# Will this change to a Trainium2 kernel pass its check?

The kernel runs 3 model parts in a row (bertb, ebf, cerebras) on the 8 cores of one Trainium2 chip. It is written with Tile and Bass and kept as a source tree under src/, which a build step joins into one file. The check builds it, runs it in the instruction-level simulator with the race detector on, and compares the outputs with a reference. The source before the change passes.

## The change

~~~diff
--- a/src/bertb/load.py
+++ b/src/bertb/load.py
@@ -10,8 +10,13 @@
 def projections(p):
     for name in ("k", "q", "v"):
         w, src = p.new("bertb.w" + name), p.ins["bertb_w_" + name][:, :].rearrange("(c k) n -> k c n", k=PARTS)
-        p.sp.dma_start(out=w[:, :, 0:64], in_=src[:, :, bass.ds(p.pid * 64, 64)])
-        p.sp.dma_start(out=w[:, :, 64:128], in_=src[:, :, bass.ds(p.pair * 64 + 512, 64)])
+        p.queue.dma_start(out=w[:, :, 0:64], in_=src[:, :, bass.ds(p.pid * 64, 64)])
+        p.queue.dma_start(out=w[:, :, 64:128], in_=src[:, :, bass.ds(p.pair * 64 + 512, 64)])
+def output_projection(p):
+    wo, src = p.new("bertb.wo"), p.ins["bertb_w_o"]
+    p.sp.dma_start(out=wo[0:64, :, :], in_=src[0:512, :].rearrange("(r d) n -> d r n", d=64))
+    for odd in range(2):
+        p.sp.dma_start(out=wo[64:128, odd::2, :], in_=src[512:768, :].rearrange("(r d) n -> d r n", d=64))
 def residuals(p):
     for part, lo in ((MAIN, SPLIT), (HEAD, 0)):
         p.sp.dma_start(out=p.new("bertb.x_" + part.name)[:], in_=p.ins["bertb_x"][bass.ds(p.pid * part.rows + lo, part.rows), :])
--- a/src/bertb/mix.py
+++ b/src/bertb/mix.py
@@ -5,12 +5,12 @@
     return exchange.Round(p, [p.new("bertb.mixT_" + part.name)[:] for part in (MAIN, HEAD)]).open()
 def send(p, r, part):
     r.all_to_all(p.get("bertb.stage_" + part.name)[:], "R p (S t) -> S p R t", t=part.rows)
-def project(p, bank, stream, part, wide):
+def project(p, bank, part, wide):
     name, n, mixT = part.name, part.rows, p.get("bertb.mixT_" + part.name)
     ps = wide.next([1024], parts=n)
     terms = [(p.get("ident")[:n, :n], p.get("bertb.x_" + name)[:]), bank.term(p, "b_o", n)]
-    wo = [stream.take(f"bertb.wo{i}") for i in range(2)]
-    rows(p, ps, terms + [(mixT[:, r, :], wo[r // 4][:, r % 4, :]) for r in range(8)], D)
+    wo = p.get("bertb.wo")
+    rows(p, ps, terms + [(mixT[:, r, :], wo[:, r, :]) for r in range(8)], D)
     return ps
 def normal(p, part, ps):
     norm.normal_rows(p, p.new("bertb.z_" + part.name), ps, part.rows)
--- a/src/bertb/plan.py
+++ b/src/bertb/plan.py
@@ -25,17 +25,9 @@
     for name in ("b_o", "b_down", "g_m", "b_m"):
         bank.add(name, "bertb_" + name, 0, D)
     return bank
-def wo_source(half):
-    def source(p):
-        src, r0 = p.ins["bertb_w_o"], 4 * half
-        out = [((slice(0, 64), slice(None), slice(None)), src[r0 * 64 : (r0 + 4) * 64, :].rearrange("(r d) n -> d r n", d=64))]
-        shared = src[512 + r0 * 32 : 512 + r0 * 32 + 128, :].rearrange("(r d) n -> d r n", d=64)
-        return out + [((slice(64, 128), slice(odd, 4, 2), slice(None)), shared) for odd in range(2)]
-    return source
 def loads():
-    out = [Load(f"bertb.wo{i}", [4, D], wo_source(i)) for i in range(2)]
-    out += [Load("bertb.up", [KC * FF], packed_source("bertb_w_up", 4), slots=4)]
-    return out + [Load(f"bertb.down{i}", [KC, D], rows_source("bertb_w_down", i * KC, KC)) for i in range(4)]
+    up = Load("bertb.up", [KC * FF], packed_source("bertb_w_up", 4), slots=4)
+    return [up] + [Load(f"bertb.down{i}", [KC, D], rows_source("bertb_w_down", i * KC, KC)) for i in range(4)]
 def bufs():
     b = []
     def add(key, free, first, last, dtype=BF16, **kw):
@@ -46,6 +38,7 @@
         add(name, [KC, 128], "b.load", "b.qkv")
     for name in ("qT", "kA", "kB"):
         add(name, [TOKENS], "b.load", "b.attn")
+    add("wo", [8, D], "b.load", "b.mix")
     add("qB", [TOKENS // 2], "b.qkv", "b.attn")
     add("v", [QT, 128], "b.qkv", "b.attn")
     add("p", [TOKENS], "b.attn", "b.attn", slots=3)
--- a/src/cerebras/attention.py
+++ b/src/cerebras/attention.py
@@ -5,17 +5,24 @@
 def emit(p, cols, ring):
     qT, kT, v, stage = (p.get("cerebras.qT"), p.get("cerebras.kT"), p.get("cerebras.v"), p.new("cerebras.stage"))
     causal, shared = p.get("cerebras.causal"), p.get("cerebras.causal_b")
-    units = [(qT[:, 0, t * PARTS : (t + 1) * PARTS], 0, causal[:, t, :], [(4 * t, None)]) for t in range(QT)]
-    units.append((p.get("cerebras.qB")[:], 1, shared[:], [(0, constants.EVEN), (4, constants.ODD)]))
-    for q, head, mask, places in units:
-        s, probs, pT, scratch, mix = (ring.next([TOKENS]), p.new("cerebras.p"), p.new("cerebras.pT"), p.new("cerebras.s"), p.new("cerebras.mix"))
-        p.pe.matmul(s[:], lhsT=q, rhs=kT[:, head, :], start=True, stop=True)
-        total = exp_rows_biased(p, probs[:], s[:], mask, scratch[:], PARTS, scratch[:])
-        transpose_probs(p, ring, probs, pT[:], PARTS, PARTS, range(QT), "dve")
-        o = ring.next([PARTS])
+    units = [(p.get("cerebras.qB")[:], 1, shared[:], [(0, constants.EVEN), (4, constants.ODD)])]
+    units += [(qT[:, 0, t * PARTS : (t + 1) * PARTS], 0, causal[:, t, :], [(4 * t, None)]) for t in range(QT)]
+    probs, totals, scores = ([], [], [])
+    for q, head, mask, _ in units:
+        scores.append(ring.next([TOKENS]))
+        p.pe.matmul(scores[-1][:], lhsT=q, rhs=kT[:, head, :], start=True, stop=True)
+    for (q, head, mask, _), s in zip(units, scores):
+        probs.append(p.new("cerebras.p"))
+        totals.append(exp_rows_biased(p, probs[-1][:], s[:], mask, PARTS))
+    outs = []
+    for (q, head, mask, _), x in zip(units, probs):
+        pT, o = p.new("cerebras.pT"), ring.next([PARTS])
+        transpose_probs(p, ring, x, pT[:], PARTS, PARTS, range(QT), "dve")
         weighted_rows(p, o[:], lambda i: pT[:, i, :], lambda i: v[:, i, head * 128 : (head + 1) * 128], QT)
+        outs.append(o)
+    for (q, head, mask, places), o, total in zip(units, outs, totals):
+        mix, oT = p.new("cerebras.mix"), ring.next([PARTS], BF16)
         p.dve.tensor_scalar(out=mix[:], in0=o[:], scalar1=inverse(p, total, PARTS), scalar2=None, op0=ALU.mult)
-        oT = ring.next([PARTS], BF16)
         p.pe.transpose(oT[:], mix[:], p.get("ident")[:])
         for at, keep in places:
             put(p, stage[:, at : at + 4, head, :], oT[:].rearrange("p (s t) -> p s t", t=OWN), cols.col(p, f"v{head}"), keep)
--- a/src/cerebras/plan.py
+++ b/src/cerebras/plan.py
@@ -65,7 +65,6 @@
         add(name, [2, TOKENS], "qkv", "attn")
     add("qB", [PARTS], "qkv", "attn")
     add("v", [QT, 256], "qkv", "attn")
-    add("s", [TOKENS], "attn", "attn", F32, slots=3)
     add("p", [TOKENS], "attn", "attn", slots=3)
     add("pT", [QT, PARTS], "attn", "attn", slots=3)
     add("mix", [PARTS], "attn", "attn", slots=3)
--- a/src/common/constants.py
+++ b/src/common/constants.py
@@ -28,7 +28,7 @@
     p.pool.memset(p.new("neg_half")[:], -0.5)
 def load_masks(p):
     table = p.nc.inline_tensor(mask_table(), name="core_masks")
-    p.sp.dma_start(out=p.new("masks")[:], in_=table[bass.ds(p.pid, 1), :, :].rearrange("a p c -> (a p) c"))
+    p.queue.dma_start(out=p.new("masks")[:], in_=table[bass.ds(p.pid, 1), :, :].rearrange("a p c -> (a p) c"))
 def mask(p, column, lo=0, hi=PARTS, n=1):
     return p.get("masks")[lo:hi, column : column + n]
 
--- a/src/common/program.py
+++ b/src/common/program.py
@@ -6,9 +6,9 @@
         self.flip = 0
     def stage(self, name):
         self.arena.now = name
-    def read_index(self):
-        self.pid = self.sp.partition_id()
-        self.pair = self.nc.s_assert_within(self.pid >> 1, 0, 3)
+    def read_index(self, engine):
+        pid = engine.partition_id()
+        self.pid, self.pair, self.queue = pid, self.nc.s_assert_within(pid >> 1, 0, 3), engine
     def evac_engine(self):
         self.flip ^= 1
         return "dve" if self.flip else "act"
--- a/src/common/softmax.py
+++ b/src/common/softmax.py
@@ -1,9 +1,9 @@
 from src.common.types import ALU, AF, BF16, F32, PARTS
-def exp_rows_biased(p, probs, scores, bias, scratch, rows, flat):
+def exp_rows_biased(p, probs, scores, bias, rows):
     top = p.small.tile([PARTS, 1], F32, name="top")
-    p.dve.tensor_tensor_reduce(out=scratch, in0=scores, in1=bias, op0=ALU.add, op1=ALU.min, scale=-1.0, scalar=1e30, accum_out=top[:rows, :])
+    p.dve.tensor_tensor_reduce(out=scores, in0=scores, in1=bias, op0=ALU.add, op1=ALU.min, scale=-1.0, scalar=1e30, accum_out=top[:rows, :])
     total = p.small.tile([PARTS, 1], F32, name="total")
-    p.act.activation(probs, flat, AF.Exp, bias=top[:rows, :], scale=-1.0, accum_out=total[:rows, :])
+    p.act.activation(probs, scores, AF.Exp, bias=top[:rows, :], scale=-1.0, accum_out=total[:rows, :])
     return total[:rows, :]
 def inverse(p, total, rows):
     inv = p.small.tile([PARTS, 1], F32, name="inv")
--- /dev/null
+++ b/src/common/warm.py
@@ -0,0 +1,5 @@
+def warm(p, n, bank):
+    ps, moving = p.arena.banks(bank, [512], name="warm"), p.get("ident")[:].unsqueeze(1).to_broadcast([128, 4, 128])
+    for _ in range(n):
+        p.pe.matmul(ps[:].rearrange("p (a b) -> p a b", a=4), lhsT=p.get("ident")[:], rhs=moving, start=True, stop=True)
+
--- a/src/ebf/attention.py
+++ b/src/ebf/attention.py
@@ -22,10 +22,10 @@
     c, pos = h // 2, stream.take(f"ebf.pos{h // 6}")
     q, k_all = p.get("ebf.qO" if h % 2 else "ebf.qE"), p.get("ebf.k_all")[:].rearrange("p r (c t) -> p r c t", t=OWN)
     halves = lambda x: x.rearrange("p (i t) -> p i t", i=2)
-    s, probs, scratch = ring.next([2, 512], parts=COLS), p.new("ebf.p"), p.new("ebf.s")
+    s, probs = ring.next([2, 512], parts=COLS), p.new("ebf.p")
     for i in range(2):
         p.pe.matmul(s[:, i, :HALF], lhsT=q[:, c, :], rhs=k_all[:, 4 * i : 4 * i + 4, c, :], start=True, stop=True)
-    total = exp_rows_biased(p, probs[:], s[:, :, :HALF], halves(pos[:, h % 6, :]), halves(scratch[:]), COLS, scratch[:])
+    total = exp_rows_biased(p, halves(probs[:]), s[:, :, :HALF], halves(pos[:, h % 6, :]), COLS)
     if h % 6 == 5:
         stream.done(f"ebf.pos{h // 6}")
     return probs, total
--- a/src/ebf/plan.py
+++ b/src/ebf/plan.py
@@ -22,8 +22,8 @@
 def loads():
     out = [Load("ebf." + key, [KC * D], packed_source("ebf_w_" + key[1])) for key in ("wk", "wv", "wq")]
     out += [Load(f"ebf.in{2 - i}", [KC, FF], packed_cols_source("ebf_w_in", (1 - i) * FF, FF), slots=2) for i in range(2)]
-    out += [Load(f"ebf.out{i}", [KC, D], rows_source("ebf_w_out", i * KC, KC)) for i in range(2)]
-    out += [Load(f"ebf.pos{i}", [HEADS // 2, TOKENS], position_source(i), parts=COLS) for i in range(2)]
+    pos = [Load(f"ebf.pos{i}", [HEADS // 2, TOKENS], position_source(i), parts=COLS) for i in range(2)]
+    out += pos[:1] + [Load(f"ebf.out{i}", [KC, D], rows_source("ebf_w_out", i * KC, KC)) for i in range(2)] + pos[1:]
     half = lambda i: Load(f"ebf.merge{i}", [KC, D], rows_source("ebf_w_merge", i * KC, KC))
     out += [half(1), Load("ebf.wo", [KC * D], packed_source("ebf_w_o")), half(0)]
     out += [Load("ebf.mup", [KC * FF], packed_source("ebf_w_mup", 2), slots=2)]
@@ -41,7 +41,7 @@
         return out + [(rows(HALO + OWN, COLS), view(0, HALO)[:, :, bass.ds(before, TOKENS)])]
     return source
 def taps():
-    cols = Columns("taps", "b.load", "b.qkv", "e.attn")
+    cols = Columns("taps", "b.load", "b.mix", "b.ffn")
     cols.add("taps", TAPS * FC, matrix("ebf_taps"))
     cols.add("merge_taps", MERGE_TAPS * FC, matrix("ebf_merge_taps"))
     return cols
@@ -49,19 +49,19 @@
     b = []
     def add(key, free, first, last, dtype=BF16, **kw):
         b.append(Buf("ebf." + key, free, dtype, first, last, **kw))
-    add("diag", [TAPS * FC, 128], "b.attn", "e.attn")
-    add("merge_diag", [MERGE_TAPS * FC, 128], "b.attn", "e.merge")
+    add("diag", [TAPS * FC, 128], "b.ffn", "e.attn")
+    add("merge_diag", [MERGE_TAPS * FC, 128], "b.ffn", "e.merge")
     add("z", [D], "e.front", "e.front", parts=OWN)
     add("ends", [2, KC, HALO], "e.front", "e.front")
-    add("edges", [8, 2 * KC * HALO], "b.ffn", "e.kv")
+    add("edges", [8, 2 * KC * HALO], "e.front", "e.kv")
     add("pick", [2, KC * HALO, 8], "e.kv", "e.kv", F32)
     add("halo", [2, KC * HALO], "e.kv", "e.kv", F32)
     add("hA", [KC, COLS], "e.front", "e.kv")
     add("hG", [KC, COLS], "e.front", "e.gate")
     add("k_own", [KC, OWN], "e.kv", "e.kv")
     add("v_own", [D], "e.kv", "e.kv", parts=OWN)
-    add("k_all", [8, KC * OWN], "b.ffn", "e.attn")
-    add("v_all", [8, D], "b.ffn", "e.attn", parts=OWN)
+    add("k_all", [8, KC * OWN], "e.front", "e.attn")
+    add("v_all", [8, D], "e.front", "e.attn", parts=OWN)
     add("qE", [KC, COLS], "b.attn", "e.attn")
     add("qO", [KC, COLS], "b.attn", "e.attn")
     add("gate", [FC, COLS], "e.gate", "e.attn")
@@ -70,7 +70,6 @@
     add("gated", [FC, NEAR], "e.attn", "e.attn")
     add("pair", [FC, NEAR], "e.attn", "e.merge")
     add("merged", [FC, OWN], "e.attn", "e.merge")
-    add("s", [TOKENS], "e.attn", "e.attn", F32, parts=COLS, slots=2)
     add("p", [TOKENS], "e.attn", "e.attn", parts=COLS, slots=2)
     add("pT", [8, COLS], "e.attn", "e.attn", parts=OWN, slots=2)
     add("mix", [D], "e.attn", "e.merge", parts=COLS)
--- a/src/schedule.py
+++ b/src/schedule.py
@@ -23,6 +23,8 @@
 from src.common.program import Program
 from src.common.stream import Stream
 from src.common.types import BF16
+from src.common.warm import warm
+from src.common.weave import Filler
 from src.common.weave import run as run_all
 from src.common.weave import weave
 from src.ebf import attention as ebf_attention
@@ -68,27 +70,28 @@
             cerebras(p, stream, cols[2], banks[2], narrow, spreads[1])
 def load(p, stream, cols, banks, taps):
     bertb_load.inputs(p)
-    p.read_index()
+    p.read_index(p.act)
     bertb_load.projections(p)
+    cols[0].load(p, p.act)
+    constants.load_masks(p)
     constants.emit(p)
     bertb_qkv.clear(p)
+    warm(p, 8, 5)
+    bertb_load.output_projection(p)
+    stream.start()
+    p.read_index(p.sp)
     taps.load(p, p.pool)
-    cols[0].load(p, p.sp)
-    constants.load_masks(p)
-    stream.start()
-    bertb_load.residuals(p)
     for b in banks:
         b.emit(p, p.pool)
     cols[1].load(p, p.pool)
     cols[2].load(p, p.sp)
+    bertb_load.residuals(p)
 def bertb(p, stream, cols, bank, taps, narrow, wide):
     p.stage("b.qkv")
     bertb_qkv.emit(p, cols[0], narrow)
-    taps.turn(p, 7)
     p.stage("b.attn")
     r, lanes = bertb_mix.open_round(p), Lanes(p, "bertb")
     ebf_front.clear_queries(p)
-    ebf_front.diagonals(p, taps, "ebf.diag", "taps", TAPS * FC, FC)
     for part in PARTS_HERE:
         p.new("bertb.mix_" + part.name)
         p.new("bertb.stage_" + part.name)
@@ -96,34 +99,37 @@
     bertb_mix.send(p, r, MAIN)
     bertb_mix.send(p, r, HEAD)
     r.close()
-    ebf_front.diagonals(p, taps, "ebf.merge_diag", "merge_taps", MERGE_TAPS * FC, FC)
     p.stage("b.mix")
     bertb_qkv.spread_norm_rows(p, bank, narrow)
-    cols[1].turn(p, 3)
-    cols[2].turn(p, 3)
-    bertb_mix.normal(p, MAIN, bertb_mix.project(p, bank, stream, MAIN, wide))
-    rows = bertb_mix.project(p, bank, stream, HEAD, wide)
-    stream.done("bertb.wo0", "bertb.wo1")
+    for c in (taps, cols[1], cols[2]):
+        c.turn(p, 3)
+    bertb_mix.normal(p, MAIN, bertb_mix.project(p, bank, MAIN, wide))
+    rows = bertb_mix.project(p, bank, HEAD, wide)
     bertb_mix.turn(p, cols[0], MAIN, narrow)
     bertb_mix.normal(p, HEAD, rows)
     p.stage("b.ffn")
+    ebf_front.diagonals(p, taps, "ebf.diag", "taps", TAPS * FC, FC)
     run_all(bertb_ffn.up(p, cols[0], stream, MAIN, narrow))
     bertb_mix.turn(p, cols[0], HEAD, narrow)
+    run_all(bertb_ffn.up(p, cols[0], stream, HEAD, narrow))
+    stream.done("bertb.up")
+    stream.hold()
     run_all(bertb_ffn.down_main(p, bank, stream, wide))
+    ebf_front.diagonals(p, taps, "ebf.merge_diag", "merge_taps", MERGE_TAPS * FC, FC)
 def ebf(p, stream, all_cols, banks, narrow, wide, spread):
     cols, bank = all_cols[1], banks[1]
+    p.stage("e.front")
     y0 = [bertb_out.tensor(p, part) for part in PARTS_HERE]
     r = ebf_kv.open_round(p, bertb_out.places(*y0))
     spread.emit(p, p.nc.inline_tensor(cerebras_tables.average(64), name="average64"))
-    p.stage("e.front")
     ebf_front.normal(p)
-    run_all(bertb_ffn.up(p, all_cols[0], stream, HEAD, narrow))
-    stream.done("bertb.up")
-    stream.hold()
-    ebf_front.own(p, r, cols, narrow)
+    head = Filler(bertb_ffn.down_head(p, banks[0], stream, BankRing(p.arena, [2, 3], "h"), spread))
+    head.some(22)
+    few = BankRing(p.arena, [0, 1], "k")
+    ebf_front.own(p, r, cols, few)
     p.stage("e.kv")
-    arrived = ebf_kv.emit(p, r, cols, bank, stream, wide, narrow)
-    run_all(bertb_ffn.down_head(p, banks[0], stream, narrow, spread))
+    arrived = ebf_kv.emit(p, r, cols, bank, stream, wide, few)
+    head.rest()
     stream.done(*(f"bertb.down{i}" for i in range(4)))
     ebf_front.halo(p, cols)
     ebf_gate.queries(p, cols, stream, narrow)
@@ -140,7 +146,6 @@
     cerebras_tables.consts(p)
     ebf_merge.finish(p, cols, stream, BankRing(p.arena, [2, 3, 4, 5], "m"))
     bertb_out.store(p, *y0)
-    stream.hold()
     p.stage("e.mlp")
     ebf_mlp.emit(p, cols, bank, stream, wide, narrow)
 def cerebras(p, stream, cols, bank, narrow, spread):
@@ -148,17 +153,20 @@
     y1_rows = ebf_out.rows(p)
     r = cerebras_front.open_round(p, y1_rows)
     spread.emit(p, p.nc.inline_tensor(cerebras_tables.average(32), name="average32"))
-    stream.resume(cerebras_front.emit(p, r, narrow))
+    cerebras_front.emit(p, r, narrow)
+    warm(p, 20, 7)
     cerebras_front.spread(p, cols)
     p.stage("c.qkv")
+    cerebras_qkv.emit(p, cols, stream, narrow)
     ebf_out.send(p, r)
-    cerebras_qkv.emit(p, cols, stream, narrow)
     cerebras_front.residual(p, y1_rows)
     p.stage("c.attn")
     cerebras_attention.emit(p, cols, narrow)
     cerebras_mix.send(p, r)
+    warm(p, 16, 7)
     p.stage("c.mix")
     cerebras_mix.emit(p, r, cols, bank, stream, narrow, spread)
+    warm(p, 16, 7)
     p.stage("c.ffn")
     ebf_out.store(p, y1_rows)
     cerebras_ffn.emit(p, r, cols, stream, BankRing(p.arena, [0, 1], "f"))
~~~

## Review

Nothing has been printed yet besides the change itself. The first question is which files make up src/, so that the schedule, which the change touches, and the files on memory and weight streaming can be opened in order.

~~~text
$ wc -l src/*
    1 src/NAME
  117 src/bertb/attention.py
   13 src/bertb/config.py
   44 src/bertb/ffn.py
   22 src/bertb/load.py
   20 src/bertb/mix.py
   13 src/bertb/out.py
   68 src/bertb/plan.py
   57 src/bertb/qkv.py
  206 src/build.py
   26 src/cerebras/attention.py
    8 src/cerebras/config.py
   25 src/cerebras/ffn.py
   23 src/cerebras/front.py
   28 src/cerebras/mix.py
    7 src/cerebras/out.py
   84 src/cerebras/plan.py
   22 src/cerebras/qkv.py
   22 src/cerebras/tables.py
   82 src/common/arena.py
   19 src/common/blocked.py
   57 src/common/columns.py
   33 src/common/constants.py
   20 src/common/exchange.py
   38 src/common/lanes.py
   41 src/common/linear.py
   39 src/common/norm.py
    4 src/common/order.py
   14 src/common/program.py
   21 src/common/rowbank.py
   22 src/common/softmax.py
   72 src/common/stream.py
   12 src/common/types.py
   19 src/common/weave.py
   35 src/ebf/attention.py
    8 src/ebf/config.py
   38 src/ebf/front.py
   77 src/ebf/gate.py
   20 src/ebf/kv.py
   27 src/ebf/merge.py
   20 src/ebf/mlp.py
    8 src/ebf/out.py
   82 src/ebf/plan.py
    5 src/main.py
  168 src/schedule.py
 1787 total
~~~

The listing answered the question: memory sits in src/common/arena.py, weight streaming in src/common/stream.py. The question now is how src/common/arena.py places buffers and banks.

~~~text
$ cat -n src/common/arena.py | sed -n '1,80p'
1	import random
2	from src.common.types import BANK, F32, PARTS, width
3	SBUF_BYTES = 192 * 1024 - 512
4	class Buf:
5	    def __init__(self, key, free, dtype, first, last, parts=PARTS, slots=1, at=None):
6	        self.key, self.free, self.dtype, self.parts, self.slots, self.at = key, list(free), dtype, parts, slots, at
7	        self.first, self.last = first, last
8	        size = width(dtype)
9	        for n in free:
10	            size *= n
11	        self.slot_bytes = -(-size // 32) * 32
12	        self.bytes = self.slot_bytes * slots
13	class Arena:
14	    def __init__(self, tc, stages, bufs):
15	        self.tc, self.order = tc, {name: i for i, name in enumerate(stages)}
16	        self.bufs, self.turn, self.live, self.now = {}, {}, {}, stages[0]
17	        for b in bufs:
18	            assert b.key not in self.bufs, b.key
19	            self.bufs[b.key] = b
20	        self._place()
21	    def _life(self, b):
22	        return self.order[b.first], self.order[b.last]
23	    def _place(self):
24	        todo = [b for b in self.bufs.values() if b.at is None]
25	        rng, span = random.Random(1), lambda b: self._life(b)[1] - self._life(b)[0] + 1
26	        for attempt in range(400):
27	            wobble = {b.key: rng.uniform(1 - attempt / 400, 1 + attempt / 400) for b in todo}
28	            steps = 2 + attempt % 6
29	            order = sorted(todo, key=lambda b: (-span(b) // steps, -b.bytes * wobble[b.key]))
30	            spot = self._first_fit(order)
31	            if spot:
32	                for b in todo:
33	                    b.at = spot[b.key]
34	                return
35	        load = {s: sum(b.bytes for b in self.bufs.values() if self._life(b)[0] <= i <= self._life(b)[1]) for s, i in self.order.items()}
36	        raise AssertionError(f"no room in {SBUF_BYTES} bytes; bytes in use by stage: {load}")
37	    def _first_fit(self, order):
38	        placed = [(*self._life(b), b.at, b.at + b.bytes) for b in self.bufs.values() if b.at is not None]
39	        spot = {}
40	        for b in order:
41	            s, e = self._life(b)
42	            assert s <= e, b.key
43	            at = 0
44	            for lo, hi in sorted((lo, hi) for first, last, lo, hi in placed if first <= e and s <= last):
45	                if at + b.bytes <= lo:
46	                    break
47	                at = max(at, hi)
48	            if at + b.bytes > SBUF_BYTES:
49	                return None
50	            spot[b.key] = at
51	            placed.append((s, e, at, at + b.bytes))
52	        return spot
53	    def table(self):
54	        rows = sorted((b for b in self.bufs.values() if b.at is not None), key=lambda b: (self._life(b)[0], b.at))
55	        return "\n".join(f"{b.key:24s} {b.at:7d} +{b.bytes:6d} {b.first}..{b.last}" for b in rows)
56	    def open(self, sbuf, psum):
57	        self.sbuf, self.psum = sbuf, psum
58	    def new(self, key):
59	        b = self.bufs[key]
60	        first, last = self._life(b)
61	        assert first <= self.order[self.now] <= last, f"{key} is planned for {b.first}..{b.last}, not for {self.now}"
62	        turn = self.turn[key] = (self.turn.get(key, -1) + 1) % b.slots
63	        name = key.replace(".", "_")
64	        t = self.sbuf.tile([b.parts, *b.free], b.dtype, name=f"{name}_{turn}", offset=b.at + turn * b.slot_bytes)
65	        self.live[key] = t
66	        return t
67	    def get(self, key):
68	        assert self.order[self.now] <= self._life(self.bufs[key])[1], f"{key} is used in {self.now}, after its last stage"
69	        return self.live[key]
70	    def banks(self, bank, free, dtype=F32, parts=PARTS, name="ps"):
71	        size = width(dtype)
72	        for n in free:
73	            size *= n
74	        assert bank * BANK + size <= 8 * BANK, (name, bank, free)
75	        return self.psum.tile([parts, *free], dtype, name=f"{name}_b{bank}", offset=bank * BANK)
76	class BankRing:
77	    def __init__(self, arena, banks, name):
78	        self.arena, self.list, self.name, self.n = arena, list(banks), name, 0
79	    def next(self, free, dtype=F32, parts=PARTS):
80	        bank = self.list[self.n % len(self.list)]
~~~

The listing showed src/common/stream.py with 72 lines. The question is how start, hold, resume, take and done order the loads and which queue carries them.

~~~text
$ cat -n src/common/stream.py | sed -n '1,72p'
1	from src.common import order
2	from src.common.arena import Buf
3	from src.common.types import BF16, PARTS
4	SLOT = 9216
5	SLOTS = 11
6	UNDER_WAY = 3
7	class Load:
8	    def __init__(self, key, shape, source, parts=PARTS, slots=1):
9	        self.key, self.shape, self.source, self.parts, self.slots = key, list(shape), source, parts, slots
10	class Stream:
11	    def __init__(self, p, loads):
12	        self.p, self.loads, self.tiles, self.next, self.held = p, loads, {}, 0, False
13	        self.sems = [p.tc.alloc_semaphore(f"stream{i}") for i in range(UNDER_WAY)]
14	        self.at, self.oldest, self.over = self._positions(), 0, set()
15	    def _positions(self):
16	        out, n = {}, 0
17	        for load in self.loads:
18	            if n % SLOTS + load.slots > SLOTS:
19	                n += SLOTS - n % SLOTS
20	            out[load.key] = n
21	            n += load.slots
22	        assert len(out) == len(self.loads)
23	        return out
24	    @staticmethod
25	    def bufs(first, last):
26	        return [Buf("ring", [SLOT // 2], BF16, first, last, slots=SLOTS, at=0)]
27	    def start(self):
28	        self._fill()
29	    def _fill(self, after=None):
30	        while self.next < len(self.loads):
31	            load = self.loads[self.next]
32	            used = self.at[self.loads[self.oldest].key] if self.oldest < self.next else self.at[load.key]
33	            if self.at[load.key] + load.slots - used > SLOTS:
34	                return
35	            section = self._issue(load)
36	            if after is not None:
37	                order.behind(self.p, section, after.ins)
38	    def _issue(self, load):
39	        p, sem = self.p, self.sems[self.next % len(self.sems)]
40	        self.next += 1
41	        at = p.arena.bufs["ring"].at + self.at[load.key] % SLOTS * SLOT
42	        tile = self.tiles[load.key] = p.arena.sbuf.tile([load.parts, *load.shape], BF16, name=load.key.replace(".", "_"), offset=at)
43	        pieces = load.source(p)
44	        with p.tc.tile_critical(name="load_" + load.key, done={(sem, 16 * len(pieces)): [tile[:]]}) as section:
45	            for part, src in pieces:
46	                p.sp.dma_start(out=tile[part], in_=src).then_inc(sem, 16)
47	        return section
48	    def take(self, key):
49	        assert key in self.tiles, f"{key} is not under way yet"
50	        return self.tiles[key]
51	    def done(self, *keys):
52	        self.over |= set(keys)
53	        while self.oldest < self.next and self.loads[self.oldest].key in self.over:
54	            self.oldest += 1
55	        if not self.held:
56	            self._fill()
57	    def hold(self):
58	        self.held = True
59	    def resume(self, after=None):
60	        self.held = False
61	        self._fill(after)
62	ALL = (slice(None),) * 3
63	def rows_source(name, lo, n):
64	    return lambda p: [(ALL, p.ins[name][lo * PARTS : (lo + n) * PARTS, :].rearrange("(c k) n -> k c n", k=PARTS))]
65	def packed_source(name, pieces=1):
66	    def source(p):
67	        src = p.ins[name][:, :].rearrange("(k c) n -> k (c n)", k=PARTS)
68	        n = src.shape[1] // pieces
69	        return [((slice(None), slice(i * n, (i + 1) * n)), src[:, i * n : (i + 1) * n]) for i in range(pieces)]
70	    return source
71	def packed_cols_source(name, lo, n):
72	    return lambda p: [(ALL, p.ins[name][:, lo : lo + n].rearrange("(k c) n -> k c n", k=PARTS))]
~~~

Arena lines 21-52 place each buffer without a fixed address by stage life and size, in an order that a seeded random factor varies, and stream lines 13-47 reuse three semaphores by load number, with wait values of 16 times the pieces; a moved load shifts that number. The question is what src/schedule.py builds.

~~~text
$ cat -n src/schedule.py | sed -n '1,80p'
1	from itertools import chain
2	from concourse import mybir
3	from src.bertb import attention as bertb_attention
4	from src.bertb import ffn as bertb_ffn
5	from src.bertb import load as bertb_load
6	from src.bertb import mix as bertb_mix
7	from src.bertb import out as bertb_out
8	from src.bertb import plan as bertb_plan
9	from src.bertb import qkv as bertb_qkv
10	from src.bertb.config import HEAD, MAIN, PARTS_HERE
11	from src.cerebras import attention as cerebras_attention
12	from src.cerebras import ffn as cerebras_ffn
13	from src.cerebras import front as cerebras_front
14	from src.cerebras import mix as cerebras_mix
15	from src.cerebras import out as cerebras_out
16	from src.cerebras import plan as cerebras_plan
17	from src.cerebras import qkv as cerebras_qkv
18	from src.cerebras import tables as cerebras_tables
19	from src.common import constants
20	from src.common.arena import Arena, BankRing, Buf
21	from src.common.blocked import Blocked
22	from src.common.lanes import Lanes
23	from src.common.program import Program
24	from src.common.stream import Stream
25	from src.common.types import BF16
26	from src.common.weave import run as run_all
27	from src.common.weave import weave
28	from src.ebf import attention as ebf_attention
29	from src.ebf import front as ebf_front
30	from src.ebf import gate as ebf_gate
31	from src.ebf import kv as ebf_kv
32	from src.ebf import merge as ebf_merge
33	from src.ebf import mlp as ebf_mlp
34	from src.ebf import out as ebf_out
35	from src.ebf import plan as ebf_plan
36	from src.ebf.config import FC, MERGE_TAPS, TAPS
37	STAGES = ["b.load", "b.qkv", "b.attn", "b.mix", "b.ffn", "e.front", "e.kv", "e.gate", "e.attn", "e.merge", "e.mlp"]
38	STAGES += ["c.front", "c.qkv", "c.attn", "c.mix", "c.ffn", "c.out"]
39	ENGINES = {getattr(mybir.EngineType, name) for name in ("PE", "Activation", "DVE", "Pool", "SP")}
40	def hand_over():
41	    return [
42	        Buf("y0.main", [768], BF16, "b.ffn", "e.merge", parts=96),
43	        Buf("y0.head", [384], BF16, "e.kv", "e.merge"),
44	        Buf("y1.own", [768], BF16, "e.mlp", "c.qkv", parts=96),
45	    ]
46	def all_loads():
47	    return bertb_plan.loads() + ebf_plan.loads() + cerebras_plan.loads()
48	def run(tc, ins, outs):
49	    cols = [bertb_plan.columns(), ebf_plan.columns(), cerebras_plan.columns()]
50	    banks = [bertb_plan.row_bank(), ebf_plan.row_bank(), cerebras_plan.row_bank()]
51	    bufs = constants.bufs(STAGES[0], STAGES[-1]) + Stream.bufs(STAGES[0], STAGES[-1]) + hand_over()
52	    bufs += bertb_plan.bufs() + ebf_plan.bufs() + cerebras_plan.bufs()
53	    taps = ebf_plan.taps()
54	    spreads = Blocked("average64", 64, 768, "b.ffn", "e.kv"), Blocked("average32", 32, 1536, "c.front", "c.ffn")
55	    for x in (*cols, *banks, taps, *spreads):
56	        bufs += x.bufs()
57	    arena = Arena(tc, STAGES, bufs)
58	    with tc.sbuf_pool(name="small", bufs=6) as small, tc.sbuf_pool(name="arena", bufs=1) as sbuf, tc.psum_pool(name="banks", bufs=1) as psum:
59	        arena.open(sbuf, psum)
60	        p = Program(tc, ins, outs, arena)
61	        p.small = small
62	        stream = Stream(p, all_loads())
63	        narrow, wide = BankRing(arena, [0, 1, 2, 3], "n"), BankRing(arena, [4, 6], "w")
64	        with tc.manual_schedule(engines=ENGINES):
65	            load(p, stream, cols, banks, taps)
66	            bertb(p, stream, cols, banks[0], taps, narrow, wide)
67	            ebf(p, stream, cols, banks, narrow, wide, spreads[0])
68	            cerebras(p, stream, cols[2], banks[2], narrow, spreads[1])
69	def load(p, stream, cols, banks, taps):
70	    bertb_load.inputs(p)
71	    p.read_index()
72	    bertb_load.projections(p)
73	    constants.emit(p)
74	    bertb_qkv.clear(p)
75	    taps.load(p, p.pool)
76	    cols[0].load(p, p.sp)
77	    constants.load_masks(p)
78	    stream.start()
79	    bertb_load.residuals(p)
80	    for b in banks:
~~~

Schedule lines 63 and 68 pass the four-bank ring [0, 1, 2, 3] as narrow to Cerebras, and line 58 opens the small pool with bufs=6. The changed attention keeps several PSUM outputs until a later loop. The question is how many ring banks transpose_probs takes in src/common/softmax.py.

~~~text
$ cat -n src/common/softmax.py | sed -n '1,22p'
1	from src.common.types import ALU, AF, BF16, F32, PARTS
2	def exp_rows_biased(p, probs, scores, bias, scratch, rows, flat):
3	    top = p.small.tile([PARTS, 1], F32, name="top")
4	    p.dve.tensor_tensor_reduce(out=scratch, in0=scores, in1=bias, op0=ALU.add, op1=ALU.min, scale=-1.0, scalar=1e30, accum_out=top[:rows, :])
5	    total = p.small.tile([PARTS, 1], F32, name="total")
6	    p.act.activation(probs, flat, AF.Exp, bias=top[:rows, :], scale=-1.0, accum_out=total[:rows, :])
7	    return total[:rows, :]
8	def inverse(p, total, rows):
9	    inv = p.small.tile([PARTS, 1], F32, name="inv")
10	    p.dve.reciprocal(inv[:rows, :], total)
11	    return inv[:rows, :]
12	def transpose_probs(p, ring, probs, out, rows, parts, tiles, engine):
13	    ps = ring.next([len(tiles), rows], BF16, parts)
14	    for i, t in enumerate(tiles):
15	        p.pe.transpose(ps[:, i, :], probs[:rows, t * parts : (t + 1) * parts], p.get("ident")[:rows, :rows])
16	    if engine == "dve":
17	        p.dve.tensor_copy(out, ps[:])
18	    else:
19	        p.act.copy(out, ps[:])
20	def weighted_rows(p, out, probs_t, values, tiles):
21	    for i in range(tiles):
22	        p.pe.matmul(out, lhsT=probs_t(i), rhs=values(i), start=i == 0, stop=i == tiles - 1)
~~~

Softmax line 13 takes one ring bank per call of transpose_probs. With three scores first, three outputs would then have to be spread over a four-bank ring, if there are three units. The question is the number of units, so what QT, OWN and TOKENS are in Cerebras, beginning with src/cerebras/config.py.

~~~text
$ cat -n src/cerebras/config.py | sed -n '1,8p'
1	TOKENS, D, HEADS, HD, FF = 256, 1536, 12, 128, 6144
2	KC = D // 128
3	OWN, BLOCKS, SPAN = 32, 4, 384
4	FF_OWN = FF // 8
5	FC = FF_OWN // 128
6	QT = TOKENS // 128
7	SCALE = 0.088388348
8	MASKED = -1e30
~~~

The config gives QT as 256 // 128 = 2, so three units with the shared one. The ring class was cut at line 80 of src/common/arena.py. The question is what BankRing.next does after choosing a bank.

~~~text
$ cat -n src/common/arena.py | sed -n '76,82p'
76	class BankRing:
77	    def __init__(self, arena, banks, name):
78	        self.arena, self.list, self.name, self.n = arena, list(banks), name, 0
79	    def next(self, free, dtype=F32, parts=PARTS):
80	        bank = self.list[self.n % len(self.list)]
81	        self.n += 1
82	        return self.arena.banks(bank, free, dtype, parts, f"{self.name}{len(free)}")
~~~

BankRing.next just counts on through its list. Counting from k, scores take k to k+2, outputs k+3, k+5, k+7, and k+7 is k+3 modulo four. The question is what the pages in docs/ say on tiles with an offset and on use after a newer overlapping tile.

~~~text
$ grep -rnE 'offset=|overlap|release|no longer|after .*new tile' docs
(library or docs, not printed)
~~~

The docs list pointed to docs/trainium-docs/programming-models/02-tile.md lines 29 to 61, which describe hand-placed tiles that may overlap. The question is what that page says of reading an older tile after a newer one on its bytes was written.

~~~text
$ cat -n docs/trainium-docs/programming-models/02-tile.md | sed -n '24,85p'
(library or docs, not printed)
~~~

The page says at line 48 that the first write to a tile placed with offset= waits for the last use of the tiles that were written before it on the same bytes. Output two of Cerebras thus waits for the scaling of output zero, a later DVE instruction; this stays open until the engine order is read. The question is what the docs say on the order that manual_schedule keeps, and on tile_critical with done.

~~~text
$ grep -rnE 'manual_schedule|done=|tile_critical|acquire=|shared_outs' docs/trainium-docs/programming-models/02-tile.md
(library or docs, not printed)
~~~

The docs grep pointed to 02-tile.md lines 140 to 149 for done counts from section entry and lines 184 to 194 for manual order by engine. The question is what lines 140 to 206 say on shared semaphores, section order and when a written order cannot be met.

~~~text
$ cat -n docs/trainium-docs/programming-models/02-tile.md | sed -n '140,206p'
(library or docs, not printed)
~~~

By page lines 147 and 157 the values in done= count from the section's entry; by lines 184 to 208 each listed engine keeps its written order inside the region under the default scheduler, and the compile stops with a deadlock where an instruction waits for a slot of a pool that nothing but work written after it on its own engine would free. Output two waits for a DVE scaling, so every PE and DVE instruction of the unit counts. The question is what src/cerebras/attention.py does in put and which engine keeps stage.

~~~text
$ cat -n src/cerebras/attention.py | sed -n '1,26p'
1	from src.cerebras.config import OWN, QT, TOKENS
2	from src.common import constants
3	from src.common.softmax import exp_rows_biased, inverse, transpose_probs, weighted_rows
4	from src.common.types import ALU, BF16, PARTS
5	def emit(p, cols, ring):
6	    qT, kT, v, stage = (p.get("cerebras.qT"), p.get("cerebras.kT"), p.get("cerebras.v"), p.new("cerebras.stage"))
7	    causal, shared = p.get("cerebras.causal"), p.get("cerebras.causal_b")
8	    units = [(qT[:, 0, t * PARTS : (t + 1) * PARTS], 0, causal[:, t, :], [(4 * t, None)]) for t in range(QT)]
9	    units.append((p.get("cerebras.qB")[:], 1, shared[:], [(0, constants.EVEN), (4, constants.ODD)]))
10	    for q, head, mask, places in units:
11	        s, probs, pT, scratch, mix = (ring.next([TOKENS]), p.new("cerebras.p"), p.new("cerebras.pT"), p.new("cerebras.s"), p.new("cerebras.mix"))
12	        p.pe.matmul(s[:], lhsT=q, rhs=kT[:, head, :], start=True, stop=True)
13	        total = exp_rows_biased(p, probs[:], s[:], mask, scratch[:], PARTS, scratch[:])
14	        transpose_probs(p, ring, probs, pT[:], PARTS, PARTS, range(QT), "dve")
15	        o = ring.next([PARTS])
16	        weighted_rows(p, o[:], lambda i: pT[:, i, :], lambda i: v[:, i, head * 128 : (head + 1) * 128], QT)
17	        p.dve.tensor_scalar(out=mix[:], in0=o[:], scalar1=inverse(p, total, PARTS), scalar2=None, op0=ALU.mult)
18	        oT = ring.next([PARTS], BF16)
19	        p.pe.transpose(oT[:], mix[:], p.get("ident")[:])
20	        for at, keep in places:
21	            put(p, stage[:, at : at + 4, head, :], oT[:].rearrange("p (s t) -> p s t", t=OWN), cols.col(p, f"v{head}"), keep)
22	def put(p, out, x, bias, keep):
23	    if keep is None:
24	        p.dve.tensor_scalar(out=out, in0=x, scalar1=bias, scalar2=None, op0=ALU.add)
25	    else:
26	        p.dve.tensor_scalar(out=out, in0=x, scalar1=bias, scalar2=constants.mask(p, keep), op0=ALU.add, op1=ALU.mult)
~~~

Attention lines 22 to 26 put every result on DVE. With k the ring start, o1 is k+5 and oT0 is k+9, the same bank modulo four; put of unit zero precedes the scaling of o1. The verdict rests on the bank order of the changed Cerebras attention. The question is whether the check on the changed kernel finds a cycle of waits there.

## Verdict

1. The change splits src/cerebras/attention.py into loops, so the three outputs (QT = 2 plus the shared unit) are scaled only in the last loop. narrow is [0, 1, 2, 3] (schedule.py 63), and BankRing.next counts modulo four (arena.py 80).
2. From ring start k the order is: scores k, k+1, k+2; o0 k+3, transpose k+4; o1 k+5, transpose k+6; o2 k+7, transpose k+8; oT0 k+9. One bank goes to each call of transpose_probs (softmax.py 13). So o2 lies on o0, and oT0 lies on o1's bank.
3. Before, each unit's scaling, oT and put were written ahead of the next unit's first instruction.
4. For a tile placed with offset=, Tile makes the first write wait for the last use of the tiles written before it on the same bytes (02-tile.md 48), and inside manual_schedule each listed engine keeps its written order under the default scheduler (184, 208); ENGINES (schedule.py 39) has PE and DVE.
5. o2 on o0 alone resolves: the scaling of o0 needs nothing behind o2.
6. oT0 on o1 closes a cycle: PE's oT0 waits for DVE's scaling of o1, which stands behind put of unit zero on DVE (attention.py 22 to 26), which reads oT0. The build likely reports a deadlock.
7. Others: a moved load shifts which of the three stream semaphores it uses (stream.py 13 to 47), but the values in done= count from the section's entry (02-tile.md 147, 157). Open: arena fit with wo, the round handshake on k_all, the warm banks. These weigh less.

Forecast: deadlock.

## The check

~~~text
tile_stack_bertb_ebf_cerebras.py: 44 modules, 1641 lines
E   concourse.bass_interp.DeadlockException: Deadlock detected!
E   Tile n1_b3_3508 (needed by I-3512, InstMatmult from src/cerebras/attention.py:26) is waiting for a slot of tag 'offset=6144 bytes=2048 bufs=1 align_bytes=32' of pool 'banks' (bufs=1); all of that tag's slots are held by n1_b3_3492.
E   If the tiles on a line above must be live at the same time, raise bufs= for their tag or give some of them another tag.
E   If tiles on the same bytes must be live at the same time, give one of them other bytes, for example with offset= or a larger ring window.
Core 0 deadlocked waiting for tile slot n1_b3_3508 (space=PSUM, bytes=262144, tag=Some("offset=6144 bytes=2048 bufs=1 align_bytes=32_banks_101")) in I-3512
(cores stuck: [0]; every core's waits and its program are in check.log)
1 failed
~~~

## Finding the cause

The check ended in a scheduler deadlock: tile n1_b3_3508, needed at src/cerebras/attention.py line 26, waits for n1_b3_3492 in bank 3. That fits oT of unit zero waiting for o1. The question is which statement stands at line 26 of the changed file and which lines precede it on DVE and PE.

~~~text
$ cat -n src/cerebras/attention.py | sed -n '1,33p'
1	from src.cerebras.config import OWN, QT, TOKENS
2	from src.common import constants
3	from src.common.softmax import exp_rows_biased, inverse, transpose_probs, weighted_rows
4	from src.common.types import ALU, BF16, PARTS
5	def emit(p, cols, ring):
6	    qT, kT, v, stage = (p.get("cerebras.qT"), p.get("cerebras.kT"), p.get("cerebras.v"), p.new("cerebras.stage"))
7	    causal, shared = p.get("cerebras.causal"), p.get("cerebras.causal_b")
8	    units = [(p.get("cerebras.qB")[:], 1, shared[:], [(0, constants.EVEN), (4, constants.ODD)])]
9	    units += [(qT[:, 0, t * PARTS : (t + 1) * PARTS], 0, causal[:, t, :], [(4 * t, None)]) for t in range(QT)]
10	    probs, totals, scores = ([], [], [])
11	    for q, head, mask, _ in units:
12	        scores.append(ring.next([TOKENS]))
13	        p.pe.matmul(scores[-1][:], lhsT=q, rhs=kT[:, head, :], start=True, stop=True)
14	    for (q, head, mask, _), s in zip(units, scores):
15	        probs.append(p.new("cerebras.p"))
16	        totals.append(exp_rows_biased(p, probs[-1][:], s[:], mask, PARTS))
17	    outs = []
18	    for (q, head, mask, _), x in zip(units, probs):
19	        pT, o = p.new("cerebras.pT"), ring.next([PARTS])
20	        transpose_probs(p, ring, x, pT[:], PARTS, PARTS, range(QT), "dve")
21	        weighted_rows(p, o[:], lambda i: pT[:, i, :], lambda i: v[:, i, head * 128 : (head + 1) * 128], QT)
22	        outs.append(o)
23	    for (q, head, mask, places), o, total in zip(units, outs, totals):
24	        mix, oT = p.new("cerebras.mix"), ring.next([PARTS], BF16)
25	        p.dve.tensor_scalar(out=mix[:], in0=o[:], scalar1=inverse(p, total, PARTS), scalar2=None, op0=ALU.mult)
26	        p.pe.transpose(oT[:], mix[:], p.get("ident")[:])
27	        for at, keep in places:
28	            put(p, stage[:, at : at + 4, head, :], oT[:].rearrange("p (s t) -> p s t", t=OWN), cols.col(p, f"v{head}"), keep)
29	def put(p, out, x, bias, keep):
30	    if keep is None:
31	        p.dve.tensor_scalar(out=out, in0=x, scalar1=bias, scalar2=None, op0=ALU.add)
32	    else:
33	        p.dve.tensor_scalar(out=out, in0=x, scalar1=bias, scalar2=constants.mask(p, keep), op0=ALU.add, op1=ALU.mult)
~~~

The message names the two tiles and the instruction that needs the newer one, so the instruction that frees the older one is still to be identified. The question is which waiting instructions check.log lists with lines of src/cerebras/attention.py.

~~~text
$ grep -rnE 'attention\.py:2[0-9]|waiting for' check.log
2:Core 0, ins I-3513, InstTensorScalarPtr from src/cerebras/attention.py:33 deadlocked waiting for instruction I-3512, InstMatmult from src/cerebras/attention.py:26 to complete in instruction I-3513
3:Core 0, ins I-3514, InstTensorScalarPtr from src/cerebras/attention.py:33 deadlocked waiting for instruction I-3512, InstMatmult from src/cerebras/attention.py:26 to complete in instruction I-3514
4:Core 0, ins I-3514, InstTensorScalarPtr from src/cerebras/attention.py:33 deadlocked waiting for instruction I-3513, InstTensorScalarPtr from src/cerebras/attention.py:33 to start in instruction I-3514
5:Core 0, ins I-3518, InstReciprocal from src/common/softmax.py:10 deadlocked waiting for instruction I-3514, InstTensorScalarPtr from src/cerebras/attention.py:33 to start in instruction I-3518
6:Core 0, ins I-3519, InstTensorScalarPtr from src/cerebras/attention.py:25 deadlocked waiting for instruction I-3518, InstReciprocal from src/common/softmax.py:10 to complete in instruction I-3519
7:Core 0, ins I-3520, InstMatmult from src/cerebras/attention.py:26 deadlocked waiting for instruction I-3519, InstTensorScalarPtr from src/cerebras/attention.py:25 to complete in instruction I-3520
8:Core 0, ins I-3520, InstMatmult from src/cerebras/attention.py:26 deadlocked waiting for instruction I-3512, InstMatmult from src/cerebras/attention.py:26 to start in instruction I-3520
9:Core 0, ins I-3521, InstTensorScalarPtr from src/cerebras/attention.py:31 deadlocked waiting for instruction I-3520, InstMatmult from src/cerebras/attention.py:26 to complete in instruction I-3521
10:Core 0, ins I-3521, InstTensorScalarPtr from src/cerebras/attention.py:31 deadlocked waiting for instruction I-3519, InstTensorScalarPtr from src/cerebras/attention.py:25 to start in instruction I-3521
11:Core 0, ins I-3525, InstReciprocal from src/common/softmax.py:10 deadlocked waiting for instruction I-3518, InstReciprocal from src/common/softmax.py:10 to start in instruction I-3525
12:Core 0, ins I-3525, InstReciprocal from src/common/softmax.py:10 deadlocked waiting for instruction I-3521, InstTensorScalarPtr from src/cerebras/attention.py:31 to start in instruction I-3525
13:Core 0, ins I-3526, InstTensorScalarPtr from src/cerebras/attention.py:25 deadlocked waiting for instruction I-3525, InstReciprocal from src/common/softmax.py:10 to complete in instruction I-3526
14:Core 0, ins I-3527, InstMatmult from src/cerebras/attention.py:26 deadlocked waiting for instruction I-3526, InstTensorScalarPtr from src/cerebras/attention.py:25 to complete in instruction I-3527
15:Core 0, ins I-3527, InstMatmult from src/cerebras/attention.py:26 deadlocked waiting for instruction I-3520, InstMatmult from src/cerebras/attention.py:26 to start in instruction I-3527
16:Core 0, ins I-3528, InstTensorScalarPtr from src/cerebras/attention.py:31 deadlocked waiting for instruction I-3527, InstMatmult from src/cerebras/attention.py:26 to complete in instruction I-3528
[cut]
~~~

Line 26 is the transpose into oT, and check.log lines 2 to 6 lead from the scaling at line 25 over softmax.py line 10 and the puts at line 33 back to line 26; the wait of line 26 for the bank stands in the deadlock message. The question for this run is whether scaling all three outputs before the first transpose removes the cycle and lets the kernel run through.

The message names I-3512, the PE transpose at src/cerebras/attention.py line 26, whose tile n1_b3_3508 needs bank 3, held by n1_b3_3492. The changed emit takes ring banks in the order s, s, s, o0, T0, o1, T1, o2, T2, oT0; with four banks the tenth tile falls on the sixth, so oT0 lies on o1. o1 is read last by the scaling at line 25 for the second unit, I-3519. On DVE this stands behind the reciprocal I-3518 and the puts I-3513 and I-3514 of the first unit, which read oT0 (check.log lines 2 to 6). So I-3512 waits for I-3519, and that waits for I-3512. The last loop of the change, lines 23 to 28, set it off by keeping o1 past the first put.

~~~diff
--- a/src/cerebras/attention.py
+++ b/src/cerebras/attention.py
@@ -20,9 +20,12 @@
         transpose_probs(p, ring, x, pT[:], PARTS, PARTS, range(QT), "dve")
         weighted_rows(p, o[:], lambda i: pT[:, i, :], lambda i: v[:, i, head * 128 : (head + 1) * 128], QT)
         outs.append(o)
-    for (q, head, mask, places), o, total in zip(units, outs, totals):
-        mix, oT = p.new("cerebras.mix"), ring.next([PARTS], BF16)
-        p.dve.tensor_scalar(out=mix[:], in0=o[:], scalar1=inverse(p, total, PARTS), scalar2=None, op0=ALU.mult)
+    mixes = []
+    for o, total in zip(outs, totals):
+        mixes.append(p.new("cerebras.mix"))
+        p.dve.tensor_scalar(out=mixes[-1][:], in0=o[:], scalar1=inverse(p, total, PARTS), scalar2=None, op0=ALU.mult)
+    for (q, head, mask, places), mix in zip(units, mixes):
+        oT = ring.next([PARTS], BF16)
         p.pe.transpose(oT[:], mix[:], p.get("ident")[:])
         for at, keep in places:
             put(p, stage[:, at : at + 4, head, :], oT[:].rearrange("p (s t) -> p s t", t=OWN), cols.col(p, f"v{head}"), keep)
~~~

The build likely gets past the cycle, because the scalings of all three outputs then stand on DVE before the first put, and the three mix slots hold them. The kernel likely passes; the arena already fit in this build, while the race detector and values of the other changes are still unseen.

~~~text
tile_stack_bertb_ebf_cerebras.py: 44 modules, 1644 lines
Relative error of output 0 in the simulator: 3.565e-03
Relative error of output 1 in the simulator: 5.371e-03
Relative error of output 2 in the simulator: 5.911e-03
1 passed
~~~

## Why

In the changed src/cerebras/attention.py the ring narrow has four banks; counted from emit's start, the first unit's oT is its tenth tile and the second unit's o its sixth, so both share a bank. The PE transpose at line 26 waited for that bank, whose older tile is last read by the second unit's DVE scaling at line 25. That scaling stood on DVE behind the first unit's puts, which read oT. The build stopped with "Deadlock detected!", naming line 26. The patch kept the ring order but moved all scalings ahead of the first oT transpose; that run passed.

In these versions of the Cerebras attention, the build failed where an output's scaling stood on DVE behind a put reading a later tile on that output's bank, and held where no scaling stood behind such a put.

Read before the verdict: src/common/arena.py:1-80, src/common/stream.py:1-72, src/schedule.py:1-80, src/common/softmax.py:1-22, src/cerebras/config.py:1-8, src/common/arena.py:76-82, docs/trainium-docs/programming-models/02-tile.md:24-85, docs/trainium-docs/programming-models/02-tile.md:140-206, src/cerebras/attention.py:1-26.
